# Will this change to a Trainium2 kernel pass its check?

The kernel runs 3 model parts in a row (gte, moonl, ernie) on the 8 cores of one Trainium2 chip. It is written with Tile and Bass and kept as a source tree under src/, which a build step joins into one file. The check builds it, runs it in the instruction-level simulator with the race detector on, and compares the outputs with a reference. The source before the change passes.

## The change

~~~diff
--- a/src/common/exchange.py
+++ b/src/common/exchange.py
@@ -2,7 +2,8 @@
 ARMS = 128
 SENT = 16
 FIRST_BITS = {1: 16, 2: 16, 3: 16, 4: 8, 5: 8, 6: 8, 7: 8}
-FIRST_GOT = sum(FIRST_BITS.values())
+FIRST_GOT_BY_DIE = [sum(n for r, n in FIRST_BITS.items() if r // 4 == d) for d in range(2)]
+FIRST_GOT = sum(FIRST_GOT_BY_DIE)
 GOT = 16
 def to_all(k, dst, src, arrived, sent, kind, pattern, **sizes):
     k.nc.gpsimd.remote_dma_broadcast_einops(dst, src, remote_sem=arrived, local_sem=sent, sizes=sizes or None, **{kind: pattern})
@@ -25,13 +26,16 @@
     first = PhysicalAddress.from_phys(logical_to_physical_core_id(arm.logical - arm.logical % 8))
     return first, get_dma_mask_from_physical(arm.pa.phys, first.phys)
 def to_first(k, slots, src, arrived):
+    pair = arrived if isinstance(arrived, tuple) else (arrived,)
+    gains = FIRST_GOT_BY_DIE if len(pair) > 1 else [FIRST_GOT]
     for arm in k.nc.gpsimd.switch_core_id(n=ARMS):
         r = arm.logical % 8
         if r:
             first, mask = route_to_first(arm)
             assert mask.bit_count() == FIRST_BITS[r], (arm.logical, mask)
-            k.nc.gpsimd.remote_dma(slots[r], src, remote_sem=arrived, local_sem=k.s.sent, pid=first.pnc, routing_id=first.rid, dma_engine_mask=mask)
-            k.nc.gpsimd.sem_inc(arrived, FIRST_GOT)
+            k.nc.gpsimd.remote_dma(slots[r], src, remote_sem=pair[r // 4 % len(pair)], local_sem=k.s.sent, pid=first.pnc, routing_id=first.rid, dma_engine_mask=mask)
+            for sem, n in zip(pair, gains):
+                k.nc.gpsimd.sem_inc(sem, n)
         if r == 0 or FIRST_BITS[r] < SENT:
             k.nc.gpsimd.sem_inc(k.s.sent, SENT - FIRST_BITS.get(r, 0))
 
--- a/src/common/fill.py
+++ b/src/common/fill.py
@@ -9,6 +9,8 @@
     def __call__(self, n):
         for _ in range(n):
             self.taken += next(self.steps, self) is not self
+    def beat(self, i, every):
+        self(i % every == every - 1)
     def to(self, n):
         self(n - self.taken)
     def rest(self):
--- a/src/common/sems.py
+++ b/src/common/sems.py
@@ -8,11 +8,11 @@
     "mtd", "op", "gt", "up", "ga", "hd", "dn", "pt", "su",
     "ro", "mt8", "mtp", "mtc", "lt", "la", "lx", "lz", "ltt", "rk", "rq", "qx", "lp", "kn", "ke", "qo_d", "qo_a", "ko", "rx", "y1", "y3",
     "fh", "fg", "fa", "fd", "fp", "fs", "mz",
-    "kp", "kev_a", "kev_d", "eq", "er", "erp", "es", "em", "emp", "ew", "ev", "en", "eo", "er2", "er3", "ex", "eg", "eh", "ed", "ef", "ey",
+    "kp", "kev_a", "kev_d", "ep", "er", "em", "ew", "en", "er3", "ex", "eh", "ed", "ef", "ey",
     "rwp", "rw", "rwa",
-    "hi", "xa", "xx1", "xp1_1", "xp1_2", "xp1_3", "l0", "xk", "xl", "xn", "xr", "xm", "xx2", "xp2_1", "xp2_2", "xp2_3", "l1", "xf1", "xp3_1", "xp3_2", "xp3_3", "xo", "xh", "x2A", "xf", "sent",
-    "s_mix", "s_x1", "s_part", "s_lat", "s_mmix", "s_h2", "s_mpart", "s_f1", "s_f2",
-    "done0", "done1", "done2",
+    "hi", "xa", "xx1", "xp1_1", "xp1_2", "xp1_3", "l0", "xk", "xl", "xn", "xr", "xm", "xx2", "xp2_1", "xp2_2", "xp2_3", "l1", "l1b", "xf1", "xp3_1", "xp3_2", "xp3_3", "xo", "xh", "x2A", "xf", "sent",
+    "s_mix", "s_x1", "s_part", "s_lat", "s_mmix", "s_mpart", "s_f2",
+    "done0", "done1", "done1b", "done2",
 )
 def make(tc):
     s = SimpleNamespace(**{n: tc.alloc_semaphore(n) for n in NAMES})
--- a/src/ernie/attn.py
+++ b/src/ernie/attn.py
@@ -1,6 +1,6 @@
 from src.common.isa import ACT, ALU, AX, spread
 from src.common.stream import landed
-from src.ernie.config import COLS, NK, SCALE, SEQ, SPLIT
+from src.ernie.config import COLS, LESS, MAXIMA, MIXED, NEW_LESS, NK, SCALE, SCORES, SEQ, SPLIT, SUMS
 PARTS = ((6, 0, SPLIT), (7, SPLIT, NK - SPLIT))
 def bank(k, part):
     b, _, n = PARTS[part]
@@ -17,44 +17,46 @@
         pe.matmul(new[:, 8 * j : 8 * j + 8], e.eq6[:, 8, j : j + 1].to_broadcast([128, 128]), q, start=j == 0, stop=j == SEQ - 1)
     for part, (_, first, n) in enumerate(PARTS):
         for t in range(n):
+            k.fill(1)
             for j in range(SEQ):
                 last = pe.matmul(bank(k, part)[:, t, 8 * j : 8 * j + 8], e.kT[:, 11 * j + first + t, :], e.eq6[:, 0:8, j], start=t == 0 and j == 0, stop=t == n - 1 and j == SEQ - 1)
-        last.then_inc(s.es, 1)
+        last.then_inc(s.ep, 1)
     k.fill(6)
     pe.wait_ge(s.em, 4)
-    pe.transpose(k.bank.f32(4, 128, rows=(0, COLS)), e.m1[:], k.c.id_f[:]).then_inc(s.emp, 1)
+    pe.transpose(k.bank.f32(4, 128, rows=(0, COLS)), e.m1[:], k.c.id_f[:]).then_inc(s.ep, 1)
     k.fill(4)
     pe.wait_ge(s.em, 6)
     for part, (_, _, n) in enumerate(PARTS):
-        pe.matmul(bank(k, part), k.c.ones[:COLS, :], spread(e.dg[:], 1, n), start=False, stop=True, skip_group_check=True).then_inc(s.emp, 1)
-    pe.matmul(new, k.c.ones[:COLS, :], e.dg[:], start=False, stop=True, skip_group_check=True).then_inc(s.emp, 1)
+        pe.matmul(bank(k, part), k.c.ones[:COLS, :], spread(e.dg[:], 1, n), start=False, stop=True, skip_group_check=True).then_inc(s.ep, 1)
+    pe.matmul(new, k.c.ones[:COLS, :], e.dg[:], start=False, stop=True, skip_group_check=True).then_inc(s.ep, 1)
     k.fill(5)
     pe.wait_ge(s.ew, 2)
     for t in range(NK):
         last = pe.matmul(k.bank.f32(4, COLS), k.c.ones[:], e.pT[:, t, :], start=t == 0, stop=t == NK - 1)
-    last.then_inc(s.ev, 1)
+    last.then_inc(s.ep, 1)
     for j in range(SEQ):
+        k.fill(1)
         for t in range(NK):
             last = pe.matmul(k.bank.f32(6, COLS)[:, 8 * j : 8 * j + 8], e.vc[:, j, t, :], e.pT[:, t, 8 * j : 8 * j + 8], start=t == 0, stop=t == NK - 1)
-    last.then_inc(s.ev, 1)
-    k.fill(3)
+    last.then_inc(s.ep, 1)
+    k.fill.to(96)
 def act(k):
     act, e, s = k.nc.scalar, k.e, k.s
     for part, (_, first, n) in enumerate(PARTS):
-        act.wait_ge(s.emp, 2 + part)
+        act.wait_ge(s.ep, LESS[part])
         act.activation(e.pT[:, first : first + n, :], bank(k, part), ACT.Exp, scale=SCALE).then_inc(s.ew, 1)
-    act.wait_ge(s.emp, 4)
+    act.wait_ge(s.ep, NEW_LESS)
     act.activation(e.pn[:], k.bank.f32(5, COLS), ACT.Exp, scale=SCALE).then_inc(s.ew, 1)
 def dve(k):
     dve, e, s = k.nc.vector, k.e, k.s
     for part, dst in enumerate((e.m1, e.m2)):
-        dve.wait_ge(s.es, part + 1)
+        dve.wait_ge(s.ep, SCORES[part])
         dve.tensor_reduce(dst[:], bank(k, part).rearrange("p t c -> p c t"), axis=AX.X, op=ALU.max).then_inc(s.em, 1)
     dve.wait_ge(s.em, 1)
     dve.tensor_tensor(e.m1[:], e.m1[:], k.bank.f32(5, COLS), op=ALU.max).then_inc(s.em, 1)
     dve.wait_ge(s.em, 3)
     dve.tensor_tensor(e.m1[:], e.m1[:], e.m2[:], op=ALU.max).then_inc(s.em, 1)
-    dve.wait_ge(s.emp, 1)
+    dve.wait_ge(s.ep, MAXIMA)
     dve.tensor_reduce(e.m3[:], k.bank.f32(4, 128, rows=(0, COLS)), axis=AX.X, op=ALU.max).then_inc(s.em, 1)
     dve.wait_ge(s.em, 5)
     dve.tensor_scalar(e.dg[:], k.c.id[:COLS, :COLS], e.m3[:], -1.0, op0=ALU.mult, op1=ALU.mult).then_inc(s.em, 1)
@@ -63,11 +65,11 @@
     groups = lambda ap: ap.rearrange("p (j g) -> p j g", g=8)
     dve.wait_ge(s.ew, 3)
     dve.tensor_tensor(groups(e.pvn[:]), groups(e.pn[:]), spread(e.qk[:, 9, :], 2, 8), op=ALU.mult).then_inc(s.en, 1)
-    dve.wait_ge(s.ev, 1)
+    dve.wait_ge(s.ep, SUMS)
     dve.tensor_tensor(e.tot[:], k.bank.f32(4, COLS), e.pn[:], op=ALU.add).then_inc(s.en, 1)
     dve.wait_ge(s.en, 2)
     dve.reciprocal(e.tot[:], e.tot[:]).then_inc(s.en, 1)
-    dve.wait_ge(s.ev, 2)
+    dve.wait_ge(s.ep, MIXED)
     dve.tensor_tensor(e.pvn[:], k.bank.f32(6, COLS), e.pvn[:], op=ALU.add).then_inc(s.en, 1)
     dve.wait_ge(s.en, 4)
     dve.tensor_tensor(e.emix[:], e.pvn[:], e.tot[:], op=ALU.mult).then_inc(s.en, 1)
--- a/src/ernie/config.py
+++ b/src/ernie/config.py
@@ -4,4 +4,5 @@
 SPLIT = 6
 FT = 3
 SCALE = 0.088388348
+PROJ, SWAP, SCORES, MAXIMA, LESS, NEW_LESS, SUMS, MIXED, OUT, ROWS, TURNED, GATE, UP, DOWN, TOTAL = 1, 2, (3, 4), 5, (6, 7), 8, 9, 10, 11, 12, 13, 14, 15, 16, 17
 
--- a/src/ernie/mlp.py
+++ b/src/ernie/mlp.py
@@ -2,7 +2,7 @@
 from src.common.exchange import FIRST_GOT
 from src.common.isa import ACT, ALU
 from src.common.stream import landed
-from src.ernie.config import FT
+from src.ernie.config import DOWN, FT, GATE, TOTAL, UP
 def pe(k):
     pe, e, s = k.nc.tensor, k.e, k.s
     for name in ("ewg", "ewu", "ewd"):
@@ -13,25 +13,25 @@
         for f in range(FT):
             for t in range(8):
                 last = pe.matmul(out[:, f], w[:, t, f * 128 : f * 128 + 128], e.h2A[:, t, :], start=t == 0, stop=t == 7)
-        last.then_inc(s.eg, 1)
+        last.then_inc(s.ep, 1)
     pe.wait_ge(s.eh, 2)
     y = k.bank.f32(7, 192).rearrange("p (t n) -> p t n", t=8)
     for m in range(8):
         for f in range(FT):
             last = pe.matmul(y[:, m, :], e.ewd[:, f, m * 128 : m * 128 + 128], e.ehid[:, f, :], start=f == 0, stop=f == FT - 1)
-    last.then_inc(s.ed, 1)
+    last.then_inc(s.ep, 1)
 def act(k):
     act, e, s = k.nc.scalar, k.e, k.s
-    act.wait_ge(s.eg, 1)
+    act.wait_ge(s.ep, GATE)
     act.activation(e.eact[:], k.bank.f32(4, 72), ACT.Silu).then_inc(s.eh, 1)
-    act.wait_ge(s.ed, 1)
+    act.wait_ge(s.ep, DOWN)
     act.copy(e.epart[:], k.bank.f32(7, 192)).then_inc(s.ed, 1)
 def dve(k):
     dve, e, s = k.nc.vector, k.e, k.s
-    dve.wait_ge(s.eg, 2)
+    dve.wait_ge(s.ep, UP)
     dve.wait_ge(s.eh, 1)
     dve.tensor_tensor(e.ehid[:].rearrange("p f n -> p (f n)"), e.eact[:], k.bank.f32(5, 72), op=ALU.mult).then_inc(s.eh, 1)
-    dve.wait_ge(s.ed, 2)
+    dve.wait_ge(s.ed, 1)
     dve.tensor_copy(e.parts[:, 0, :], e.epart[:]).then_inc(s.ef, 1)
 def clear(k):
     k.nc.gpsimd.wait_ge(k.s.ko, 2)
@@ -42,7 +42,7 @@
     k.nc.gpsimd.wait_ge(k.s.ones, 7)
 def pool(k):
     e, s = k.e, k.s
-    k.nc.gpsimd.wait_ge(s.ed, 2)
+    k.nc.gpsimd.wait_ge(s.ed, 1)
     exchange.to_first(k, [e.parts[:, r, :] for r in range(8)], e.epart[:], s.xf)
 def finish_pe(k):
     pe, e, s = k.nc.tensor, k.e, k.s
@@ -50,8 +50,8 @@
     pe.wait_ge(s.xf, FIRST_GOT)
     for r in range(8):
         last = pe.matmul(k.bank.f32(6, 192), k.c.id[:], e.parts[:, r, :], start=r == 0, stop=r == 7)
-    last.then_inc(s.ey, 1)
-    pe.wait_ge(s.ey, 2)
+    last.then_inc(s.ep, 1)
+    pe.wait_ge(s.ey, 1)
     for half in range(2):
         for t in range(4):
             last = pe.transpose(k.bank.bf(4 + half, 512, rows=(0, 24))[:, t * 128 : t * 128 + 128], e.yT[:, 4 * half + t, :], k.c.id[:])
@@ -59,7 +59,7 @@
 def finish_dve(k):
     dve, e, s = k.nc.vector, k.e, k.s
     dve.wait_ge(s.x2A, FIRST_GOT)
-    dve.wait_ge(s.ey, 1)
+    dve.wait_ge(s.ep, TOTAL)
     out = e.yT[:].rearrange("p t (i r) -> p t r i", i=3)
     dve.tensor_tensor(out, k.bank.f32(6, 192).rearrange("p (t r i) -> p t r i", t=8, r=8), e.x2A[:].rearrange("p r (t i) -> p t r i", t=8), op=ALU.add).then_inc(s.ey, 1)
     dve.wait_ge(s.rwp, 4)
--- a/src/ernie/oproj.py
+++ b/src/ernie/oproj.py
@@ -4,6 +4,7 @@
 from src.common.isa import ACT, ALU, cast, spread
 from src.common.norms import act_rstd
 from src.common.stream import landed
+from src.ernie.config import OUT, ROWS, TURNED
 def out(k):
     return k.bank.f32(7, 48).rearrange("p (t n) -> p t n", t=8)
 def pe(k):
@@ -13,22 +14,22 @@
     for m in range(8):
         for g in range(8):
             last = pe.matmul(out(k)[:, m, :], e.ewo[:, g, m * 128 : m * 128 + 128], e.emix[:, g::8], start=g == 0, stop=g == 7)
-    last.then_inc(s.eo, 1)
-    k.fill(18)
+    last.then_inc(s.ep, 1)
+    k.fill(48)
     pe.wait_ge(s.nq, 6)
     for t in range(8):
         last = pe.matmul(k.bank.f32(5, 3), k.c.ones[:], e.esq2[:, t, :], start=t == 0, stop=t == 7)
     last.then_inc(s.ns, 1)
-    k.fill(6)
+    k.fill(24)
     pe.wait_ge(s.no, 7)
     for t in range(8):
         last = pe.transpose(k.bank.bf(4, 1024, rows=(0, 3))[:, t * 128 : t * 128 + 128], e.eh2[:, t, :], k.c.id[:])
-    last.then_inc(s.er2, 1)
-    k.fill.to(192)
+    last.then_inc(s.ep, 1)
+    k.fill.rest()
     pe.wait_ge(s.xh, GOT)
     for t in range(8):
         last = pe.transpose(k.bank.bf(6, 192)[:, 24 * t : 24 * t + 24], e.h2R[:, t * 128 : t * 128 + 128], k.c.id[:24, :24])
-    last.then_inc(s.er2, 1)
+    last.then_inc(s.ep, 1)
 def act(k):
     act, e, s = k.nc.scalar, k.e, k.s
     act.wait_ge(s.ex, 3)
@@ -37,7 +38,7 @@
     act_rstd(k, k.bank.f32(5, 3), 1024, k.c.eps[:, 1:2], 5, e.ers2[:])
 def dve(k):
     dve, e, s = k.nc.vector, k.e, k.s
-    dve.wait_ge(s.eo, 1)
+    dve.wait_ge(s.ep, OUT)
     dve.tensor_copy(e.xoS[:], out(k)[:, :, 3:6]).then_inc(s.ex, 1)
     dve.tensor_tensor(e.ex2[:], out(k)[:, :, 0:3], e.x6[:, 0], op=ALU.add).then_inc(s.ex, 1)
     dve.wait_ge(s.ex, 2)
@@ -51,11 +52,11 @@
     dve.tensor_tensor(e.eh2[:], e.exg2[:], spread(e.ers2[:], 1, 8), op=ALU.mult).then_inc(s.no, 1)
 def dve_rows(k):
     dve, e, s = k.nc.vector, k.e, k.s
-    dve.wait_ge(s.er2, 1)
+    dve.wait_ge(s.ep, ROWS)
     dve.tensor_copy(e.hrow[:], k.bank.bf(4, 1024, rows=(0, 3))).then_inc(s.er3, 1)
 def dve_all(k):
     dve, e, s = k.nc.vector, k.e, k.s
-    dve.wait_ge(s.er2, 2)
+    dve.wait_ge(s.ep, TURNED)
     dve.tensor_copy(e.h2A[:].rearrange("p t n -> p (t n)"), k.bank.bf(6, 192)).then_inc(s.er3, 1)
 def pool(k):
     pool, e, s = k.nc.gpsimd, k.e, k.s
--- a/src/ernie/qkv.py
+++ b/src/ernie/qkv.py
@@ -2,6 +2,7 @@
 from src.common.isa import ACT, ALU, cast, spread
 from src.common.norms import act_rstd
 from src.common.stream import landed
+from src.ernie.config import PROJ, SWAP
 def act(k):
     act, e, s = k.nc.scalar, k.e, k.s
     act.wait_ge(s.y3, 1)
@@ -23,10 +24,11 @@
         w, first = ((e.ewq, 128 * j), (e.ewk, 0), (e.ewv, 0))[max(0, j - 7)]
         for t in range(8):
             last = pe.matmul(ps[:, j], w[:, t, first : first + 128], e.eh6[:, :, t, :], start=t == 0, stop=t == 7)
-    last.then_inc(s.eq, 1)
+            k.fill.beat(t, 5)
+    last.then_inc(s.ep, 1)
     k.fill(3)
     pe.wait_ge(s.er, 1)
-    pe.matmul(k.bank.f32(5, 54), k.c.swap_f[:], e.qk[:, 0:9].rearrange("p j n -> p (j n)"), start=True, stop=True).then_inc(s.erp, 1)
+    pe.matmul(k.bank.f32(5, 54), k.c.swap_f[:], e.qk[:, 0:9].rearrange("p j n -> p (j n)"), start=True, stop=True).then_inc(s.ep, 1)
     k.fill(2)
 def dve(k):
     dve, e, s = k.nc.vector, k.e, k.s
@@ -35,11 +37,13 @@
     dve.wait_ge(s.ng, 5)
     dve.wait_ge(s.nr, 5)
     dve.tensor_tensor(e.eh6[:], e.exg[:], spread(e.ers[:].rearrange("p (s n) -> p s n", s=2), 2, 8), op=ALU.mult).then_inc(s.no, 1)
-    dve.wait_ge(s.eq, 1)
+def dve_turn(k):
+    dve, e, s = k.nc.vector, k.e, k.s
+    dve.wait_ge(s.ep, PROJ)
     dve.tensor_copy(e.qk[:].rearrange("p j n -> p (j n)"), k.bank.f32(4, 60)).then_inc(s.er, 1)
     dve.wait_ge(s.er, 1)
     dve.tensor_scalar(e.et[:], e.qk[:, 0:9], k.c.ecs[:, 0:1], None, op0=ALU.mult).then_inc(s.er, 1)
     dve.wait_ge(s.er, 2)
-    dve.wait_ge(s.erp, 1)
+    dve.wait_ge(s.ep, SWAP)
     dve.scalar_tensor_tensor(e.eq6[:].rearrange("p j n -> p (j n)"), k.bank.f32(5, 54), k.c.ecs[:, 1:2], e.et[:].rearrange("p j n -> p (j n)"), op0=ALU.mult, op1=ALU.add).then_inc(s.er, 1)
 
--- a/src/moonl/first.py
+++ b/src/moonl/first.py
@@ -24,7 +24,7 @@
 def pool_send(k):
     m, s = k.m, k.s
     k.nc.gpsimd.wait_ge(s.fh, 2)
-    exchange.to_die(k, [(x, m.hF[:, SLOT.index(x)], m.hF[:, OWN], s.xf1) for x in range(1, 4)], s.s_f1)
+    exchange.to_die(k, [(x, m.hF[:, SLOT.index(x)], m.hF[:, OWN], s.xf1) for x in range(1, 4)], s.sent)
 def pool_clear(k):
     k.nc.gpsimd.wait_ge(k.s.op, 1)
     k.nc.gpsimd.memset(k.m.mwd[:, 5], 0.0).then_inc(k.s.mz, 1)
@@ -45,6 +45,7 @@
     for f in range(len(HIDDEN)):
         for i in range(8):
             last = pe.matmul(out[:, i], m.mwd[:, f, i * 128 : i * 128 + 128], m.fhid[:, f, :], start=f == 0 and i == 0, stop=f == len(HIDDEN) - 1 and i == 7)
+        k.fill(1)
     last.then_inc(s.fd, 1)
     k.fill(24)
 def act(k):
--- a/src/moonl/oproj.py
+++ b/src/moonl/oproj.py
@@ -48,5 +48,5 @@
 def pool(k):
     first.pool_send(k)
     k.nc.gpsimd.wait_ge(k.s.no, 5)
-    exchange.to_die(k, [(x, k.m.h2[:, x], k.m.h2[:, 0], k.s.xx2) for x in range(1, 4)], k.s.s_h2)
+    exchange.to_die(k, [(x, k.m.h2[:, x], k.m.h2[:, 0], k.s.xx2) for x in range(1, 4)], k.s.sent)
 
--- a/src/moonl/plan.py
+++ b/src/moonl/plan.py
@@ -1,6 +1,6 @@
 from src.common.arena import ACTS, ACTS_END, END, KB, LAND, LAND_END, W1, W2, W3, stack
 from src.common.isa import BF, F32, P
-KEEP = stack(LAND + 16 * KB, LAND_END, ("land1", (64, 8, 1024), BF), ("latA", (P, 8, 2, 64), BF), ("krA", (96, 8, 64), BF), ("qA", (96, 8, 128), BF))
+KEEP = stack(LAND + 16 * KB, LAND_END, ("land1", (64, 4, 1024), BF), ("land1b", (64, 4, 1024), BF), ("latA", (P, 8, 2, 64), BF), ("krA", (96, 8, 64), BF), ("qA", (96, 8, 128), BF))
 MLP = {**stack(W1, W2, ("mwd", (P, 6, 1024), BF)), **stack(W2, W3, ("mwg", (P, 8, 704), BF), ("mwu", (P, 8, 704), BF))}
 OUT = stack(W3 + 34 * KB, END, ("mwo", (P, 8, 1024), BF))
 IN = stack(W3, W3 + 34 * KB, ("wq9", (P, 9, 12, 128), BF), ("wkv", (P, 8, 288), BF), ("lift", (P, 2, 2, 128), BF), ("tab", (64, 2, 16), BF), ("tab8", (64, 2, 8, 16), BF))
--- a/src/moonl/rows.py
+++ b/src/moonl/rows.py
@@ -1,4 +1,7 @@
 from src.common import exchange
+from src.common.exchange import FIRST_GOT_BY_DIE
+def landing(k, r):
+    return (k.m.land1, k.m.land1b)[r // 4][:, r % 4, :]
 def half(k, x):
     return k.bank.bf(2 + x, 512, rows=(0, 64))
 def pe(k):
@@ -19,9 +22,15 @@
     dve, m, s = k.nc.vector, k.m, k.s
     dve.wait_ge(s.rw, 3)
     dve.wait_ge(s.rwa, 1)
-    dve.tensor_copy(m.land1[:, 0, :], m.mrows[:]).then_inc(s.rw, 1)
+    dve.tensor_copy(landing(k, 0), m.mrows[:]).then_inc(s.rw, 1)
 def pool(k):
     k.nc.gpsimd.wait_ge(k.s.rw, 3)
     k.nc.gpsimd.wait_ge(k.s.rwa, 1)
-    exchange.to_first(k, [k.m.land1[:, r, :] for r in range(8)], k.m.mrows[:], k.s.l1)
+    exchange.to_first(k, [landing(k, r) for r in range(8)], k.m.mrows[:], (k.s.l1, k.s.l1b))
+def pool_done(k):
+    pool, s = k.nc.gpsimd, k.s
+    pool.wait_ge(s.rw, 4)
+    for arrived, n, done in ((s.l1, FIRST_GOT_BY_DIE[0], s.done1), (s.l1b, FIRST_GOT_BY_DIE[1], s.done1b)):
+        pool.wait_ge(arrived, n)
+        pool.sem_inc(done, 1)
 
--- a/src/schedule.py
+++ b/src/schedule.py
@@ -38,9 +38,8 @@
     items += [gate(s.s_lat, 4 * SENT), gate(s.mz, 1)] + m_loads.down_w(k) + e_loads.key_value_w(k)
     items += [gate(s.kev_a, 8), gate(s.kev_d, 9)] + e_loads.queries(k)
     items += [gate(s.s_mmix, SENT)] + values
-    out = e_loads.out_w(k)
-    items += [gate(s.s_f1, 3 * SENT), gate(s.s_h2, 3 * SENT)] + out[:2]
-    items += [gate(s.s_f2, 4 * SENT)] + out[2:] + e_loads.gate_w(k) + e_loads.down_w(k) + e_loads.up_w(k)
+    items += [gate(s.s_f2, 4 * SENT)] + e_loads.out_w(k)
+    items += e_loads.gate_w(k) + e_loads.up_w(k) + e_loads.down_w(k)
     return items
 def sp(k):
     nc, s = k.nc, k.s
@@ -78,14 +77,11 @@
     m_oproj.pool(k)
     m_first.pool(k)
     e_oproj.pool(k)
-    m_mlp.pool(k, (0, 1))
+    m_mlp.pool(k, (0, 1, 2))
     e_mlp.pool(k)
-    m_mlp.pool(k, (2,))
     m_rows.pool(k)
-    nc.gpsimd.wait_ge(s.rw, 4)
-    nc.gpsimd.wait_ge(s.l1, FIRST_GOT)
-    nc.gpsimd.sem_inc(s.done1, 1)
-    for sem, sends in ((s.s_mpart, 3), (s.s_f1, 3), (s.s_f2, 4), (s.sent, 7)):
+    m_rows.pool_done(k)
+    for sem, sends in ((s.s_mpart, 3), (s.s_f2, 4), (s.sent, 13)):
         nc.gpsimd.wait_ge(sem, sends * SENT)
 def pe(k):
     k.pid_pe = k.nc.tensor.partition_id()
@@ -117,7 +113,6 @@
     e_attn.pe(k)
     e_oproj.pe(k)
     e_mlp.pe(k)
-    k.fill.rest()
     m_rows.pe(k)
     e_mlp.finish_pe(k)
 def act(k):
@@ -139,12 +134,10 @@
     e_qkv.act(k)
     m_mlp.act_up(k, (0,))
     e_attn.act(k)
-    m_mlp.act_up(k, (1,))
+    m_mlp.act_up(k, (1, 2))
     e_oproj.act(k)
-    m_mlp.act_up(k, (2,), back=False)
-    m_mlp.act_parts(k, (0, 1))
+    m_mlp.act_parts(k, (0, 1, 2))
     e_mlp.act(k)
-    m_mlp.act_parts(k, (2,))
     m_rows.act(k)
     e_mlp.finish_act(k)
 def dve(k):
@@ -164,13 +157,13 @@
     m_oproj.dve(k)
     m_first.dve(k)
     e_qkv.dve(k)
+    m_mlp.dve_up(k, (0,))
+    e_qkv.dve_turn(k)
     e_attn.dve(k)
-    m_mlp.dve_up(k, (0,))
     e_attn.dve_mix(k)
+    m_mlp.dve_up(k, (1, 2))
     e_oproj.dve(k)
-    m_mlp.dve_up(k, (1,))
     e_oproj.dve_rows(k)
-    m_mlp.dve_up(k, (2,))
     e_oproj.dve_all(k)
     e_mlp.dve(k)
     m_mlp.dve_sum(k, (0, 1, 2))
@@ -185,15 +178,18 @@
     s = k.s
     k.ga, k.ma = g_attn.describe(k), m_attn.describe(k)
     placed = [t[:] for part in (k.c, k.g, k.m, k.e) for t in vars(part).values()] + [k.bank.all[:]]
-    rows = {s.done0: k.g.land0[:], s.done1: k.m.land1[:]}
+    rows = {s.done0: k.g.land0[:], s.done1: k.m.land1[:], s.done1b: k.m.land1b[:]}
     done = {(sem, 1): [t] for sem, t in rows.items()} | {(s.done2, 2): [t for t in placed if all(t.tensor.name != r.tensor.name for r in rows.values())]}
     with tc.tile_critical(name="layers", done=done):
         for program in (sp, pool, pe, act, dve):
             program(k)
     out = outs[0][:, :].rearrange("(j r) d -> j r d", r=8)
+    out1 = outs[1][:, :].rearrange("(i r) d -> i r d", r=8)
     with tc.If(k.pid == 0):
-        nc.sync.dma_start(out[16:80], k.g.land0[0:64])
-        nc.sync.dma_start(out[0:16], k.g.land0[64:80])
-        nc.sync.dma_start(outs[1][:, :].rearrange("(i r) d -> i r d", r=8), k.m.land1[:])
+        for r in range(8):
+            nc.sync.dma_start(out[16:80, r], k.g.land0[0:64, r])
+            nc.sync.dma_start(out[0:16, r], k.g.land0[64:80, r])
+        for r in range(8):
+            nc.sync.dma_start(out1[:, r], m_rows.landing(k, r))
     nc.scalar.dma_start(outs[2][:, :], k.e.erows[:])
 
~~~

## Review

The diff reorders the vector, scalar and Pool programs in src/schedule.py and splits src/ernie/qkv.py's dve. What order do the sp, pool and pe programs have before the change?

~~~text
$ cat -n src/schedule.py | sed -n '44,123p'
44	    return items
45	def sp(k):
46	    nc, s = k.nc, k.s
47	    first = g_loads.inputs(k) + g_loads.out_w(k) + g_loads.gate_w(k)
48	    stream.issue(k, first, window=sems.RING)
49	    k.pid = nc.sync.partition_id()
50	    rest = loads(k)
51	    k.at = stream.places(first + rest)
52	    stream.issue(k, rest, len(first))
53	    nc.sync.wait_ge(s.rw, 2)
54	    nc.sync.wait_ge(s.l0, FIRST_GOT)
55	    nc.sync.nop().then_inc(s.done0, 1)
56	def pool(k):
57	    nc, s = k.nc, k.s
58	    consts.pool(k)
59	    g_qkv.pool_fill(k)
60	    g_qkv.pool(k, k.g.wkh, k.g.wk, "wk")
61	    g_turn.pool(k)
62	    g_qkv.pool(k, k.g.wqh, k.g.wq, "wq")
63	    exchange.hello(k)
64	    consts.pool_loads(k)
65	    attention.pool(k, k.ga)
66	    g_attn.pool(k)
67	    g_oproj.pool(k)
68	    m_reorder.pool(k)
69	    m_first.pool_clear(k)
70	    g_mlp.pool(k)
71	    m_inp.pool(k)
72	    m_proj.pool(k)
73	    m_lift.pool(k)
74	    g_rows.pool(k)
75	    attention.pool(k, k.ma)
76	    e_mlp.clear(k)
77	    m_attn.pool(k)
78	    m_oproj.pool(k)
79	    m_first.pool(k)
80	    e_oproj.pool(k)
81	    m_mlp.pool(k, (0, 1))
82	    e_mlp.pool(k)
83	    m_mlp.pool(k, (2,))
84	    m_rows.pool(k)
85	    nc.gpsimd.wait_ge(s.rw, 4)
86	    nc.gpsimd.wait_ge(s.l1, FIRST_GOT)
87	    nc.gpsimd.sem_inc(s.done1, 1)
88	    for sem, sends in ((s.s_mpart, 3), (s.s_f1, 3), (s.s_f2, 4), (s.sent, 7)):
89	        nc.gpsimd.wait_ge(sem, sends * SENT)
90	def pe(k):
91	    k.pid_pe = k.nc.tensor.partition_id()
92	    k.nc.tensor.wait_ge(k.s.ones, 1)
93	    warm.keep(k, 6, 7)
94	    g_turn.pe(k, (0, 1, 2))
95	    g_turn.pe_biases(k)
96	    g_qkv.pe(k, 0)
97	    g_turn.pe(k, (3, 4))
98	    g_turn.pe_tables(k)
99	    g_qkv.pe(k, 1)
100	    g_qkv.pe(k, 2)
101	    g_qkv.pe_values(k)
102	    g_attn.pe(k, k.ga)
103	    g_turn.pe_own(k)
104	    params.pe(k)
105	    g_oproj.pe(k)
106	    g_mlp.pe(k)
107	    m_inp.pe(k)
108	    m_proj.pe(k)
109	    g_rows.pe(k)
110	    e_keys.pe(k)
111	    m_lift.pe(k)
112	    m_attn.pe(k, k.ma)
113	    m_oproj.pe(k)
114	    k.fill.give(m_mlp.steps(k))
115	    m_first.pe(k)
116	    e_qkv.pe(k)
117	    e_attn.pe(k)
118	    e_oproj.pe(k)
119	    e_mlp.pe(k)
120	    k.fill.rest()
121	    m_rows.pe(k)
122	    e_mlp.finish_pe(k)
123	def act(k):
~~~

Those lines showed the PE order: line 114 hands m_mlp.steps to k.fill, with rest at line 120; by the diff, fill calls stand in m_first.pe and in the pe of e_qkv, e_attn and e_oproj; sp, pool and pe came in full, act's body did not. The called name m_mlp.steps points on: what does src/moonl/mlp.py do per step, and which waits sit in steps?

~~~text
$ cat -n src/moonl/mlp.py | sed -n '1,60p'
1	from src.common import exchange, mlp, norms
2	from src.common.exchange import GOT
3	from src.common.isa import ALU
4	from src.moonl.config import CFG
5	G0, D0, P0 = 6, 4, 3
6	def steps(k):
7	    pe, m, s = k.nc.tensor, k.m, k.s
8	    pe.wait_ge(s.no, 5)
9	    pe.wait_ge(s.xx2, 3 * GOT)
10	    for g in range(len(CFG.GROUPS)):
11	        yield from mlp.up_steps(k, CFG, m.h2[:], m.mwg, m.mwu, g, G0)
12	    yield from mlp.down_steps(k, CFG, m.mhid, m.mwd, G0)
13	def act_up(k, groups, back=True):
14	    k.nc.scalar.preload_act_table(CFG.FUNC)
15	    for g in groups:
16	        mlp.up_act(k, CFG, k.m.mact, g, G0)
17	    if back:
18	        k.nc.scalar.preload_act_table_set(norms.TABLES)
19	def act_parts(k, runs):
20	    for j in runs:
21	        mlp.part_act(k, CFG, k.m.mpart, j, D0)
22	def dve_up(k, groups):
23	    for g in groups:
24	        mlp.up_dve(k, CFG, k.m.mact, k.m.mhid, g, G0)
25	def dve_sum(k, runs):
26	    m, s = k.m, k.s
27	    mlp.sum_dve(k, CFG, m.x2[:].rearrange("p t n -> p (t n)"), m.mrecv, m.mu[:], (s.xp2_1, s.xp2_2, s.xp2_3), 3, runs)
28	def dve_last(k):
29	    dve, m, s = k.nc.vector, k.m, k.s
30	    dve.wait_ge(s.su, 6)
31	    dve.wait_ge(s.dn, D0 + 4)
32	    dve.tensor_tensor(m.y1T[:].rearrange("p t n -> p (t n)"), mlp.out(k, CFG, 0), m.mu[:], op=ALU.add).then_inc(s.y1, 1)
33	def pool(k, runs):
34	    m, s = k.m, k.s
35	    for j in runs:
36	        x = CFG.ORDER[j]
37	        k.nc.gpsimd.wait_ge(s.pt, P0 + j + 1)
38	        exchange.to_die(k, [(x, m.mrecv[:, x - 1], m.mpart[:, x - 1], (s.xp2_1, s.xp2_2, s.xp2_3)[x - 1])], s.s_mpart)
~~~

Lines 6-12 of src/moonl/mlp.py yield from mlp.up_steps and mlp.down_steps, imported from src/common; counts start at G0 6, D0 4, P0 3, and the banks were not shown. The import points to src/common/mlp.py: where does it yield, which waits does it place on the PE, and which banks do up and down use?

~~~text
$ cat -n src/common/mlp.py | sed -n '1,75p'
1	from src.common.isa import ALU
2	SLOTS = 4
3	def bank(k, cfg, b, j):
4	    n = SLOTS * cfg.TOK
5	    return k.bank.f32(b, n, at=j * n)
6	def whole(k, cfg, b, g):
7	    return k.bank.f32(b, len(cfg.GROUPS[g]) * SLOTS * cfg.TOK)
8	def out(k, cfg, slot):
9	    return k.bank.f32(cfg.DOWN + slot, cfg.KT * cfg.TOK)
10	def up_steps(k, cfg, xp, wg, wu, g, g0):
11	    pe, s = k.nc.tensor, k.s
12	    if g >= 2:
13	        pe.wait_ge(s.hd, g0 + g - 1)
14	    for w, b, sem in ((wg, g % 2, s.gt), (wu, 2 + g % 2, s.up)):
15	        for j, f in enumerate(cfg.GROUPS[g]):
16	            first = cfg.TILES[f]
17	            dst = bank(k, cfg, b, j).rearrange("p (s n) -> p s n", s=SLOTS)
18	            for t in range(cfg.KT):
19	                last = pe.matmul(dst, w[:, t, first : first + 128], xp[:, :, t, :], start=t == 0, stop=t == cfg.KT - 1)
20	                if t == cfg.KT - 1 and f == cfg.GROUPS[g][-1]:
21	                    last.then_inc(sem, 1)
22	                yield
23	def up_act(k, cfg, buf, g, g0):
24	    act, s = k.nc.scalar, k.s
25	    src = whole(k, cfg, g % 2, g)
26	    act.wait_ge(s.gt, g0 + g + 1)
27	    if g >= 2:
28	        act.wait_ge(s.hd, g0 + g - 1)
29	    act.activation(buf[:, g % 2, : src.shape[1]], src, cfg.FUNC).then_inc(s.ga, 1)
30	def up_dve(k, cfg, buf, hid, g, g0):
31	    dve, s = k.nc.vector, k.s
32	    src, tiles = whole(k, cfg, 2 + g % 2, g), cfg.GROUPS[g]
33	    dve.wait_ge(s.up, g0 + g + 1)
34	    dve.wait_ge(s.ga, g0 + g + 1)
35	    dst = hid[:, tiles[0] : tiles[-1] + 1, :].rearrange("p m n -> p (m n)")
36	    dve.tensor_tensor(dst, buf[:, g % 2, : src.shape[1]], src, op=ALU.mult).then_inc(s.hd, 1)
37	def down_steps(k, cfg, hid, wd, g0):
38	    pe, s = k.nc.tensor, k.s
39	    for slot in cfg.ORDER:
40	        ps = out(k, cfg, slot)
41	        for g, tiles in enumerate(cfg.GROUPS):
42	            if slot == cfg.ORDER[0]:
43	                pe.wait_ge(s.hd, g0 + (max(g + 1, len(cfg.GROUPS) - 1) if cfg.DOWN < 4 else g + 1))
44	            for f in tiles:
45	                for m in range(cfg.KT):
46	                    last = pe.matmul(ps[:, m * cfg.TOK : (m + 1) * cfg.TOK], wd[:, f, m * 128 : (m + 1) * 128], hid[:, f, slot * cfg.TOK : (slot + 1) * cfg.TOK],
47	                                     start=f == 0 and m == 0, stop=f == len(cfg.TILES) - 1 and m == cfg.KT - 1)
48	                    if f == len(cfg.TILES) - 1 and m == cfg.KT - 1:
49	                        last.then_inc(s.dn, 1)
50	                    yield
51	def part_act(k, cfg, part, j, d0):
52	    act, s = k.nc.scalar, k.s
53	    x = cfg.ORDER[j]
54	    act.wait_ge(s.dn, d0 + j + 1)
55	    act.copy(part[:, x - 1], out(k, cfg, x)).then_inc(s.pt, 1)
56	def sum_dve(k, cfg, x, recv, u, arrived, u0, runs=range(SLOTS - 1)):
57	    dve, s = k.nc.vector, k.s
58	    for j in runs:
59	        slot = cfg.ORDER[j]
60	        dve.wait_ge(arrived[slot - 1], 16)
61	        if j:
62	            dve.wait_ge(s.su, u0 + j)
63	        dve.tensor_tensor(u, u if j else x, recv[:, slot - 1], op=ALU.add).then_inc(s.su, 1)
~~~

src/common/mlp.py showed it: yield at lines 22 and 50; PE waits on hd at lines 13 and 43; up banks g%2 and 2+g%2; up_dve waits for up at line 33. The diff puts dve_up(0) ahead of dve_turn, which raises er, so the fills before the er wait matter. How many does src/moonl/first.py hold?

~~~text
$ cat -n src/moonl/first.py | sed -n '1,75p'
1	from src.common import exchange
2	from src.common.exchange import GOT
3	from src.common.isa import ALU, BF, spread
4	from src.common.norms import TABLES
5	from src.common.stream import landed
6	from src.moonl.config import CFG, FIRST, HIDDEN
7	SLOT = (1, 0, 2, 3)
8	OWN = SLOT.index(0)
9	N = 8 * FIRST
10	COLS = len(SLOT) * FIRST
11	def normed(k):
12	    return k.m.hF[:, :, 0 : N // 2].bitcast(BF).rearrange("p b (t n) -> p b t n", t=8)
13	def residual(k):
14	    return k.m.hF[:, :, N // 2 : N // 2 + N]
15	def down(k):
16	    return k.bank.f32(6, 8 * COLS).rearrange("p (m b n) -> p b m n", m=8, b=len(SLOT))
17	def columns(ap):
18	    return ap.rearrange("p (t n) -> p t n", t=8)
19	def dve_copy(k):
20	    k.nc.vector.tensor_copy(columns(residual(k)[:, OWN]), k.m.x2[:, :, 0:FIRST]).then_inc(k.s.fh, 1)
21	def dve_norm(k):
22	    m, s = k.m, k.s
23	    k.nc.vector.tensor_tensor(normed(k)[:, OWN], m.xg2[:, :, 0:FIRST], spread(m.rs2[:, 0:FIRST], 1, 8), op=ALU.mult).then_inc(s.fh, 1)
24	def pool_send(k):
25	    m, s = k.m, k.s
26	    k.nc.gpsimd.wait_ge(s.fh, 2)
27	    exchange.to_die(k, [(x, m.hF[:, SLOT.index(x)], m.hF[:, OWN], s.xf1) for x in range(1, 4)], s.s_f1)
28	def pool_clear(k):
29	    k.nc.gpsimd.wait_ge(k.s.op, 1)
30	    k.nc.gpsimd.memset(k.m.mwd[:, 5], 0.0).then_inc(k.s.mz, 1)
31	def pe(k):
32	    pe, m, s = k.nc.tensor, k.m, k.s
33	    for name in ("mwg", "mwu", "mwd"):
34	        landed(k, pe, name)
35	    pe.wait_ge(s.fh, 2)
36	    pe.wait_ge(s.xf1, 3 * GOT)
37	    for w, b in ((m.mwg, 4), (m.mwu, 5)):
38	        out = k.bank.f32(b, len(HIDDEN) * COLS).rearrange("p (f b n) -> p f b n", f=len(HIDDEN), b=len(SLOT))
39	        for f, first in enumerate(HIDDEN):
40	            for t in range(8):
41	                last = pe.matmul(out[:, f], w[:, t, first : first + 128], normed(k)[:, :, t, :], start=t == 0, stop=t == 7)
42	        last.then_inc(s.fg, 1)
43	    pe.wait_ge(s.fa, 2)
44	    out = k.bank.f32(6, 8 * COLS).rearrange("p (m c) -> p m c", m=8)
45	    for f in range(len(HIDDEN)):
46	        for i in range(8):
47	            last = pe.matmul(out[:, i], m.mwd[:, f, i * 128 : i * 128 + 128], m.fhid[:, f, :], start=f == 0 and i == 0, stop=f == len(HIDDEN) - 1 and i == 7)
48	    last.then_inc(s.fd, 1)
49	    k.fill(24)
50	def act(k):
51	    act, m, s = k.nc.scalar, k.m, k.s
52	    act.preload_act_table(CFG.FUNC)
53	    act.wait_ge(s.fg, 1)
54	    act.activation(m.fact[:], k.bank.f32(4, len(HIDDEN) * COLS), CFG.FUNC).then_inc(s.fa, 1)
55	    act.preload_act_table_set(TABLES)
56	def dve(k):
57	    dve, m, s = k.nc.vector, k.m, k.s
58	    dve.wait_ge(s.fg, 2)
59	    dve.wait_ge(s.fa, 1)
60	    dve.tensor_tensor(m.fhid[:].rearrange("p f c -> p (f c)"), m.fact[:], k.bank.f32(5, len(HIDDEN) * COLS), op=ALU.mult).then_inc(s.fa, 1)
61	    dve.wait_ge(s.fd, 1)
62	    dve.tensor_copy(m.fpart[:].rearrange("p b (m n) -> p b m n", m=8), down(k)).then_inc(s.fp, 1)
63	    for j, x in enumerate((0, 1)):
64	        b = SLOT.index(x)
65	        dve.tensor_tensor(columns(m.fu[:, j]), columns(residual(k)[:, b]), down(k)[:, b], op=ALU.add).then_inc(s.fs, 1)
66	    flat = lambda ap: ap.rearrange("p j n -> p (j n)")
67	    for x in range(1, 4):
68	        dve.wait_ge(s.fs, x + 1)
69	        dve.wait_ge((s.xp3_1, s.xp3_2, s.xp3_3)[x - 1], 2 * GOT if x == 3 else GOT)
70	        out = k.e.x6[:].rearrange("p j t n -> p (j t n)") if x == 3 else flat(m.fu[:])
71	        dve.tensor_tensor(out, flat(m.fu[:]), flat(m.frecv[:, x - 1]), op=ALU.add).then_inc(s.y3 if x == 3 else s.fs, 1)
72	def pool(k):
73	    m, s = k.m, k.s
74	    k.nc.gpsimd.wait_ge(s.fp, 1)
75	    two, three = SLOT.index(2), SLOT.index(3)
~~~

src/moonl/first.py holds k.fill(24) at line 49; the diff adds one fill per HIDDEN entry in the loop of line 45, whose length those lines do not give. Where are GROUPS, HIDDEN, TILES, KT, DOWN and ORDER set, how does k.fill count, and where else in src/ is k.fill called?

~~~text
$ grep -rnE 'k\.fill|class Fill|self\.(steps|taken)|(GROUPS|HIDDEN|TILES|KT|DOWN|ORDER|FIRST|TOK)\b *=|SimpleNamespace\(.*(GROUPS|TILES)|ORDER=|GROUPS=|^NK|^FIRST' src
src/gte/config.py:3:KT = 6
src/gte/config.py:4:TOK = 80
src/gte/config.py:5:HIDDEN = [128 * f for f in range(6)]
src/gte/config.py:6:GROUPS = [(f,) for f in range(6)]
src/gte/config.py:9:TILES = ((0, 1, 2), (3, 4), (5, 6, 7))
src/gte/config.py:10:CFG = SimpleNamespace(KT=KT, TOK=TOK, TILES=HIDDEN, GROUPS=GROUPS, FUNC=FUNC, DOWN=4, ORDER=(1, 2, 3, 0))
src/gte/attn.py:36:    return SimpleNamespace(tiles=TILES, t=5, slots=2, m0=0, t0=0, h0=0, scores=scores, scores_t=scores_t, values=values, bank_m=bank_m, bank_t=bank_t,
src/gte/loads.py:3:ORDER = (1, 2, 3, 4, 0)
src/ernie/config.py:3:NK = 11
src/ernie/attn.py:23:    k.fill(6)
src/ernie/attn.py:26:    k.fill(4)
src/ernie/attn.py:31:    k.fill(5)
src/ernie/attn.py:40:    k.fill(3)
src/ernie/qkv.py:17:    k.fill(6)
src/ernie/qkv.py:27:    k.fill(3)
src/ernie/qkv.py:30:    k.fill(2)
src/ernie/oproj.py:17:    k.fill(18)
src/ernie/oproj.py:22:    k.fill(6)
src/ernie/oproj.py:27:    k.fill.to(192)
src/ernie/keys.py:2:GROUPS = [list(range(g, min(g + 4, 66))) for g in range(0, 66, 4)]
src/moonl/first.py:49:    k.fill(24)
src/moonl/config.py:3:KT, TOK = 8, 64
src/moonl/config.py:4:HIDDEN = [128 * f for f in range(5)] + [576]
src/moonl/config.py:5:GROUPS = [(0, 1), (2, 3), (4, 5)]
src/moonl/config.py:6:FIRST = 3
src/moonl/config.py:10:CFG = SimpleNamespace(KT=KT, TOK=TOK, TILES=HIDDEN, GROUPS=GROUPS, FUNC=FUNC, DOWN=0, ORDER=(1, 3, 2, 0))
src/moonl/plan.py:22:FIRST = stack(ATT["mix"][0] + KB, ACTS_END, ("hF", (P, 4, 36), F32), ("frecv", (P, 3, 2, 24), BF), ("fact", (P, 72), F32), ("fhid", (P, 6, 12), BF), ("fpart", (P, 4, 24), BF), ("fu", (P, 2, 24), F32))
src/moonl/plan.py:23:FIRST_END = FIRST["fu"][0] + 192
src/moonl/inp.py:6:TILES = [0, 1, 2, 3, 4, 5, 0, 1]
src/schedule.py:114:    k.fill.give(m_mlp.steps(k))
src/schedule.py:120:    k.fill.rest()
src/common/fill.py:4:class Fill:
src/common/fill.py:8:        self.steps, self.taken = steps, 0
src/common/fill.py:11:            self.taken += next(self.steps, self) is not self
src/common/fill.py:13:        self(n - self.taken)
src/common/fill.py:15:        run(self.steps)
src/common/exchange.py:4:FIRST_BITS = {1: 16, 2: 16, 3: 16, 4: 8, 5: 8, 6: 8, 7: 8}
src/common/exchange.py:5:FIRST_GOT = sum(FIRST_BITS.values())
~~~

GROUPS are three pairs, HIDDEN has 6 entries, KT is 8, DOWN is 0 (src/moonl/config.py); fill calls came out in full. Per src/common/mlp.py a group is 2*2*8 = 32 steps; m_first now fills 6+24 = 30. Next, the merged and renamed semaphores: which lines in src/ still use the dropped names, sent, ed, ey, or land1?

~~~text
$ grep -rnE '\bs\.(sent|eq|erp|es|emp|ev|eo|er2|eg|ed|ey|s_f1|s_f2|s_h2|l1|done1)\b|land1\b|\.ey\b' src
src/ernie/mlp.py:16:        last.then_inc(s.eg, 1)
src/ernie/mlp.py:22:    last.then_inc(s.ed, 1)
src/ernie/mlp.py:25:    act.wait_ge(s.eg, 1)
src/ernie/mlp.py:27:    act.wait_ge(s.ed, 1)
src/ernie/mlp.py:28:    act.copy(e.epart[:], k.bank.f32(7, 192)).then_inc(s.ed, 1)
src/ernie/mlp.py:31:    dve.wait_ge(s.eg, 2)
src/ernie/mlp.py:34:    dve.wait_ge(s.ed, 2)
src/ernie/mlp.py:45:    k.nc.gpsimd.wait_ge(s.ed, 2)
src/ernie/mlp.py:53:    last.then_inc(s.ey, 1)
src/ernie/mlp.py:54:    pe.wait_ge(s.ey, 2)
src/ernie/mlp.py:62:    dve.wait_ge(s.ey, 1)
src/ernie/mlp.py:64:    dve.tensor_tensor(out, k.bank.f32(6, 192).rearrange("p (t r i) -> p t r i", t=8, r=8), e.x2A[:].rearrange("p r (t i) -> p t r i", t=8), op=ALU.add).then_inc(s.ey, 1)
src/ernie/attn.py:22:        last.then_inc(s.es, 1)
src/ernie/attn.py:25:    pe.transpose(k.bank.f32(4, 128, rows=(0, COLS)), e.m1[:], k.c.id_f[:]).then_inc(s.emp, 1)
src/ernie/attn.py:29:        pe.matmul(bank(k, part), k.c.ones[:COLS, :], spread(e.dg[:], 1, n), start=False, stop=True, skip_group_check=True).then_inc(s.emp, 1)
src/ernie/attn.py:30:    pe.matmul(new, k.c.ones[:COLS, :], e.dg[:], start=False, stop=True, skip_group_check=True).then_inc(s.emp, 1)
src/ernie/attn.py:35:    last.then_inc(s.ev, 1)
src/ernie/attn.py:39:    last.then_inc(s.ev, 1)
src/ernie/attn.py:44:        act.wait_ge(s.emp, 2 + part)
src/ernie/attn.py:46:    act.wait_ge(s.emp, 4)
src/ernie/attn.py:51:        dve.wait_ge(s.es, part + 1)
src/ernie/attn.py:57:    dve.wait_ge(s.emp, 1)
src/ernie/attn.py:66:    dve.wait_ge(s.ev, 1)
src/ernie/attn.py:70:    dve.wait_ge(s.ev, 2)
src/ernie/qkv.py:26:    last.then_inc(s.eq, 1)
src/ernie/qkv.py:29:    pe.matmul(k.bank.f32(5, 54), k.c.swap_f[:], e.qk[:, 0:9].rearrange("p j n -> p (j n)"), start=True, stop=True).then_inc(s.erp, 1)
src/ernie/qkv.py:38:    dve.wait_ge(s.eq, 1)
src/ernie/qkv.py:43:    dve.wait_ge(s.erp, 1)
src/ernie/oproj.py:16:    last.then_inc(s.eo, 1)
src/ernie/oproj.py:26:    last.then_inc(s.er2, 1)
src/ernie/oproj.py:31:    last.then_inc(s.er2, 1)
src/ernie/oproj.py:40:    dve.wait_ge(s.eo, 1)
src/ernie/oproj.py:54:    dve.wait_ge(s.er2, 1)
src/ernie/oproj.py:58:    dve.wait_ge(s.er2, 2)
src/ernie/oproj.py:64:    exchange.to_partner(k, e.xoR[:], e.xoS[:], s.xo, s.sent)
src/ernie/oproj.py:66:    exchange.to_all(k, e.h2R[:], e.hrow[:], s.xh, s.sent, "repeat", "R i n -> S (R i) n")
src/moonl/first.py:27:    exchange.to_die(k, [(x, m.hF[:, SLOT.index(x)], m.hF[:, OWN], s.xf1) for x in range(1, 4)], s.s_f1)
src/moonl/first.py:77:                        (3, m.frecv[:, 2, 0], m.fpart[:, three], s.xp3_3), (3, m.frecv[:, 2, 1], m.fpart[:, two], s.xp3_3)], s.s_f2)
src/moonl/rows.py:22:    dve.tensor_copy(m.land1[:, 0, :], m.mrows[:]).then_inc(s.rw, 1)
src/moonl/rows.py:26:    exchange.to_first(k, [k.m.land1[:, r, :] for r in range(8)], k.m.mrows[:], k.s.l1)
(52 lines in all)
~~~

The diff also drops the gates on s_f1 and s_h2 ahead of e_loads.out_w and swaps up_w and down_w behind gate_w. Which stacks do ewo, ewg, ewu, ewd, hF and h2 take, and which lines place or load them?

~~~text
$ grep -rnE '"(ewo|ewg|ewu|ewd|hF|h2|h2A|mpart|mhid)"|^(W[0-9]|ACTS|ACTS_END|END|LAND|LAND_END|KB)\b|ATT\b|FIRST_END|(ewo|ewg|ewu|ewd)\b.*(load|piece|part|Load)' src
src/gte/plan.py:11:ATT = stack(
src/gte/plan.py:23:PLAN = {**KEEP, **MLP, **WO, **IN, **ATT, **OWN, **ACT}
src/ernie/mlp.py:8:    for name in ("ewg", "ewu", "ewd"):
src/ernie/plan.py:7:QUERIES = stack(W0, W0 + 22 * KB, ("ewq", (P, 8, 1024), BF), ("ewu", (P, 8, 384), BF))
src/ernie/plan.py:8:GATE = stack(W0 + 22 * KB, W1, ("ewg", (P, 8, 384), BF))
src/ernie/plan.py:10:SMALL = stack(W2 + 22 * KB, W3, ("ewk", (P, 8, 128), BF), ("ewv", (P, 8, 128), BF), ("ewd", (P, 3, 1024), BF), ("hrow", (3, 1024), BF))
src/ernie/plan.py:11:OUT = stack(W3 + 34 * KB, END, ("ewo", (P, 8, 1024), BF))
src/ernie/plan.py:13:ACTS = stack(
src/ernie/plan.py:14:    moonl.FIRST_END, ACTS_END,
src/ernie/plan.py:17:    ("emix", (P, 48), BF), ("xoS", (P, 8, 3), F32), ("ex2", (P, 8, 3), F32), ("esq2", (P, 8, 3), BF), ("exg2", (P, 8, 3), F32), ("ers2", (P, 3), F32), ("eh2", (P, 8, 3), BF), ("h2A", (P, 8, 24), BF),
src/ernie/plan.py:20:ROWS = stack(moonl.ACT["mhid"][0], moonl.ACT["mpart"][0], ("erows", (24, 1024), BF))
src/ernie/loads.py:15:    return pieces("ewd", k.e.ewd[:], by_row(k, "ernie_w_down"), 3)
src/ernie/loads.py:19:    return pieces("ewo", k.e.ewo[:], by_row(k, "ernie_w_o"), 2)
src/ernie/loads.py:21:    return pieces("ewg", k.e.ewg[:], by_row(k, "ernie_w_gate"), 4)
src/ernie/loads.py:23:    return pieces("ewu", k.e.ewu[:], by_row(k, "ernie_w_up"), 4)
src/ernie/oproj.py:11:    landed(k, pe, "ewo")
src/moonl/plan.py:8:ATT = stack(
src/moonl/plan.py:17:    ("mixR", (64, 8, 128), BF), ("x2", (P, 8, 64), F32), ("xg2", (P, 8, 64), F32), ("rs2", (P, 64), F32), ("h2", (P, 4, 8, 64), BF),
src/moonl/plan.py:18:    ("mact", (P, 2, 512), F32), ("mhid", (P, 6, 256), BF), ("mpart", (P, 3, 512), BF), ("mrecv", (P, 3, 512), BF), ("y1T", (P, 8, 64), BF),
src/moonl/plan.py:20:LATE = {**stack(ACT["xg2"][0], ACT["rs2"][0], ("mu", (P, 512), F32)), **stack(ACT["mact"][0], ACT["mhid"][0], ("mrows", (64, 1024), BF)),
src/moonl/plan.py:21:        **stack(ACT["mpart"][0], ACT["mrecv"][0], ("sq2", (P, 8, 64), BF)), **stack(ACT["mrecv"][0], ACT["y1T"][0], ("mixT", (P, 8, 64), BF))}
src/moonl/plan.py:22:FIRST = stack(ATT["mix"][0] + KB, ACTS_END, ("hF", (P, 4, 36), F32), ("frecv", (P, 3, 2, 24), BF), ("fact", (P, 72), F32), ("fhid", (P, 6, 12), BF), ("fpart", (P, 4, 24), BF), ("fu", (P, 2, 24), F32))
src/moonl/plan.py:23:FIRST_END = FIRST["fu"][0] + 192
src/moonl/plan.py:24:PLAN = {**KEEP, **MLP, **OUT, **IN, **ATT, **ACT, **LATE, **FIRST}
src/common/arena.py:3:KB = 1024
src/common/arena.py:5:LAND, LAND_END = 21 * KB, 58 * KB
src/common/arena.py:6:ACTS, ACTS_END = 58 * KB, 97 * KB
src/common/arena.py:7:W0, W1, W2, W3, END = 97 * KB, 125 * KB, 137 * KB, 171 * KB, 223 * KB + 512
~~~

src/ernie/plan.py put ewo at W3+34 KB to END, and src/moonl/plan.py put hF and h2 in activation stacks, so that load touches neither. The list of old semaphore names was cut at 40 of 52 lines, so sent stays open. First the deadlock question: where do the fills and the er wait stand in src/ernie/qkv.py?

~~~text
$ cat -n src/ernie/qkv.py | sed -n '1,46p'
1	from src.common.consts import col
2	from src.common.isa import ACT, ALU, cast, spread
3	from src.common.norms import act_rstd
4	from src.common.stream import landed
5	def act(k):
6	    act, e, s = k.nc.scalar, k.e, k.s
7	    act.wait_ge(s.y3, 1)
8	    act.activation(e.esq[:], e.x6[:], ACT.Square).then_inc(s.nq, 1)
9	    act.wait_ge(s.ns, 7)
10	    act_rstd(k, k.bank.f32(7, 6), 1024, k.c.eps[:, 1:2], 4, e.ers[:])
11	def pe(k):
12	    pe, e, s = k.nc.tensor, k.e, k.s
13	    pe.wait_ge(s.nq, 5)
14	    for t in range(8):
15	        last = pe.matmul(k.bank.f32(7, 6).rearrange("p (s n) -> p s n", s=2), k.c.ones[:], e.esq[:, :, t, :], start=t == 0, stop=t == 7)
16	    last.then_inc(s.ns, 1)
17	    k.fill(6)
18	    for name in ("ewk", "ewv", "ewq"):
19	        landed(k, pe, name)
20	    pe.wait_ge(s.no, 6)
21	    ps = k.bank.f32(4, 60).rearrange("p (j s n) -> p j s n", j=10, s=2)
22	    for j in range(10):
23	        w, first = ((e.ewq, 128 * j), (e.ewk, 0), (e.ewv, 0))[max(0, j - 7)]
24	        for t in range(8):
25	            last = pe.matmul(ps[:, j], w[:, t, first : first + 128], e.eh6[:, :, t, :], start=t == 0, stop=t == 7)
26	    last.then_inc(s.eq, 1)
27	    k.fill(3)
28	    pe.wait_ge(s.er, 1)
29	    pe.matmul(k.bank.f32(5, 54), k.c.swap_f[:], e.qk[:, 0:9].rearrange("p j n -> p (j n)"), start=True, stop=True).then_inc(s.erp, 1)
30	    k.fill(2)
31	def dve(k):
32	    dve, e, s = k.nc.vector, k.e, k.s
33	    dve.wait_ge(s.y3, 1)
34	    dve.tensor_tensor(e.exg[:], e.x6[:], spread(cast(col(k, "ernie_g_a"), 3), 1, 2), op=ALU.mult).then_inc(s.ng, 1)
35	    dve.wait_ge(s.ng, 5)
36	    dve.wait_ge(s.nr, 5)
37	    dve.tensor_tensor(e.eh6[:], e.exg[:], spread(e.ers[:].rearrange("p (s n) -> p s n", s=2), 2, 8), op=ALU.mult).then_inc(s.no, 1)
38	    dve.wait_ge(s.eq, 1)
39	    dve.tensor_copy(e.qk[:].rearrange("p j n -> p (j n)"), k.bank.f32(4, 60)).then_inc(s.er, 1)
40	    dve.wait_ge(s.er, 1)
41	    dve.tensor_scalar(e.et[:], e.qk[:, 0:9], k.c.ecs[:, 0:1], None, op0=ALU.mult).then_inc(s.er, 1)
42	    dve.wait_ge(s.er, 2)
43	    dve.wait_ge(s.erp, 1)
44	    dve.scalar_tensor_tensor(e.eq6[:].rearrange("p j n -> p (j n)"), k.bank.f32(5, 54), k.c.ecs[:, 1:2], e.et[:].rearrange("p j n -> p (j n)"), op0=ALU.mult, op1=ALU.add).then_inc(s.er, 1)
~~~

The er wait is at line 28 of src/ernie/qkv.py; ahead of it stand fills of 6 (line 17), 3 (line 27) and one per j from the new beat at t=4, so 30+6+10+3 = 49, past 32: no cycle there. The merged send counts give the pattern: which lines in src/ use sent, l1, done1 or land1 outside those printed?

~~~text
$ grep -rnE 's\.sent\b|sent=|\bsent\)|gate\(|land1\b|FIRST_GOT|s\.l1\b|done1\b|isinstance|def (landed|places|issue)|preload_act_table' src
src/gte/mlp.py:24:    act.preload_act_table(CFG.FUNC)
src/gte/mlp.py:27:    act.preload_act_table_set(norms.TABLES)
src/ernie/mlp.py:2:from src.common.exchange import FIRST_GOT
src/ernie/mlp.py:50:    pe.wait_ge(s.xf, FIRST_GOT)
src/ernie/mlp.py:61:    dve.wait_ge(s.x2A, FIRST_GOT)
src/ernie/oproj.py:64:    exchange.to_partner(k, e.xoR[:], e.xoS[:], s.xo, s.sent)
src/ernie/oproj.py:66:    exchange.to_all(k, e.h2R[:], e.hrow[:], s.xh, s.sent, "repeat", "R i n -> S (R i) n")
src/moonl/first.py:52:    act.preload_act_table(CFG.FUNC)
src/moonl/first.py:55:    act.preload_act_table_set(TABLES)
src/moonl/mlp.py:14:    k.nc.scalar.preload_act_table(CFG.FUNC)
src/moonl/mlp.py:18:        k.nc.scalar.preload_act_table_set(norms.TABLES)
src/moonl/rows.py:22:    dve.tensor_copy(m.land1[:, 0, :], m.mrows[:]).then_inc(s.rw, 1)
src/moonl/rows.py:26:    exchange.to_first(k, [k.m.land1[:, r, :] for r in range(8)], k.m.mrows[:], k.s.l1)
src/moonl/plan.py:3:KEEP = stack(LAND + 16 * KB, LAND_END, ("land1", (64, 8, 1024), BF), ("latA", (P, 8, 2, 64), BF), ("krA", (96, 8, 64), BF), ("qA", (96, 8, 128), BF))
src/schedule.py:4:from src.common.exchange import FIRST_GOT, SENT
src/schedule.py:35:    items += [gate(s.s_mix, 2 * SENT)] + m_loads.latent(k)
src/schedule.py:36:    items += [gate(s.s_x1, 3 * SENT)] + m_loads.out_w(k) + m_loads.gate_up_w(k)
src/schedule.py:37:    items += [gate(s.s_part, 3 * SENT), gate(s.dn, 4)] + e_loads.keys(k)
src/schedule.py:38:    items += [gate(s.s_lat, 4 * SENT), gate(s.mz, 1)] + m_loads.down_w(k) + e_loads.key_value_w(k)
src/schedule.py:39:    items += [gate(s.kev_a, 8), gate(s.kev_d, 9)] + e_loads.queries(k)
src/schedule.py:40:    items += [gate(s.s_mmix, SENT)] + values
src/schedule.py:42:    items += [gate(s.s_f1, 3 * SENT), gate(s.s_h2, 3 * SENT)] + out[:2]
src/schedule.py:43:    items += [gate(s.s_f2, 4 * SENT)] + out[2:] + e_loads.gate_w(k) + e_loads.down_w(k) + e_loads.up_w(k)
src/schedule.py:54:    nc.sync.wait_ge(s.l0, FIRST_GOT)
src/schedule.py:86:    nc.gpsimd.wait_ge(s.l1, FIRST_GOT)
src/schedule.py:87:    nc.gpsimd.sem_inc(s.done1, 1)
src/schedule.py:88:    for sem, sends in ((s.s_mpart, 3), (s.s_f1, 3), (s.s_f2, 4), (s.sent, 7)):
src/schedule.py:125:    k.nc.scalar.preload_act_table_set("natural_log_exp_and_others")
src/schedule.py:188:    rows = {s.done0: k.g.land0[:], s.done1: k.m.land1[:]}
src/schedule.py:197:        nc.sync.dma_start(outs[1][:, :].rearrange("(i r) d -> i r d", r=8), k.m.land1[:])
src/common/stream.py:5:def gate(sem, count):
src/common/stream.py:7:def places(items):
src/common/stream.py:12:def issue(k, items, i=0, window=WINDOW):
src/common/stream.py:23:def landed(k, engine, name):
src/common/exchange.py:5:FIRST_GOT = sum(FIRST_BITS.values())
src/common/exchange.py:11:    to_all(k, k.c.hello[:], k.c.zero[0:16, 0:16], k.s.hi, k.s.sent, "repeat", "R p f -> S p R f")
src/common/exchange.py:12:def to_partner(k, dst, src, arrived, sent):
src/common/exchange.py:17:def to_die(k, moves, sent):
src/common/exchange.py:33:            k.nc.gpsimd.remote_dma(slots[r], src, remote_sem=arrived, local_sem=k.s.sent, pid=first.pnc, routing_id=first.rid, dma_engine_mask=mask)
src/common/exchange.py:34:            k.nc.gpsimd.sem_inc(arrived, FIRST_GOT)
(69 lines in all)
~~~

Those lines showed s.sent used as a send counter, and the printed src/schedule.py lines wait on it at line 88 alone; 29 of 69 lines were cut. The pattern did not name s_mpart; done1 showed at lines 87 and 188 of src/schedule.py, both in the diff. The diff moves m_rows.pe off k.fill.rest and act_parts earlier: what orders its writes to banks 2 and 3 after part_act's reads?

~~~text
$ cat -n src/moonl/rows.py | sed -n '1,27p'
1	from src.common import exchange
2	def half(k, x):
3	    return k.bank.bf(2 + x, 512, rows=(0, 64))
4	def pe(k):
5	    pe, m, s = k.nc.tensor, k.m, k.s
6	    pe.wait_ge(s.pt, 6)
7	    pe.wait_ge(s.y1, 1)
8	    for x in range(2):
9	        for t in range(4):
10	            last = pe.transpose(half(k, x)[:, t * 128 : t * 128 + 128], m.y1T[:, 4 * x + t, :], k.c.id[:])
11	        last.then_inc(s.rwp, 1)
12	def act(k):
13	    k.nc.scalar.wait_ge(k.s.rwp, 3)
14	    k.nc.scalar.copy(k.m.mrows[:, 512:1024], half(k, 1)).then_inc(k.s.rwa, 1)
15	def dve(k):
16	    k.nc.vector.wait_ge(k.s.rwp, 2)
17	    k.nc.vector.tensor_copy(k.m.mrows[:, 0:512], half(k, 0)).then_inc(k.s.rw, 1)
18	def dve_land(k):
19	    dve, m, s = k.nc.vector, k.m, k.s
20	    dve.wait_ge(s.rw, 3)
21	    dve.wait_ge(s.rwa, 1)
22	    dve.tensor_copy(m.land1[:, 0, :], m.mrows[:]).then_inc(s.rw, 1)
23	def pool(k):
24	    k.nc.gpsimd.wait_ge(k.s.rw, 3)
25	    k.nc.gpsimd.wait_ge(k.s.rwa, 1)
26	    exchange.to_first(k, [k.m.land1[:, r, :] for r in range(8)], k.m.mrows[:], k.s.l1)
~~~

Line 6 of src/moonl/rows.py waits for pt 6 before bank 2 or 3 is written, so the part_act copies stay ahead. The diff removes two gates and swaps ewu with ewd in the load list, so places and windows shift. How do gate, places, issue and landed in src/common/stream.py derive semaphore and count?

~~~text
$ cat -n src/common/stream.py | sed -n '1,40p'
1	from src.common.sems import RING
2	WINDOW = 6
3	def load(name, dst, src):
4	    return (name, dst, src)
5	def gate(sem, count):
6	    return (None, sem, count)
7	def places(items):
8	    at = {}
9	    for i, (name, _, _) in enumerate(x for x in items if x[0]):
10	        at.setdefault(name, []).append(i)
11	    return at
12	def issue(k, items, i=0, window=WINDOW):
13	    sp, ring = k.nc.sync, k.s.ring
14	    for name, a, b in items:
15	        if name is None:
16	            sp.wait_ge(a, b)
17	            continue
18	        for j in (i - RING, i - window):
19	            if j >= 0 and (j == i - window or window < RING):
20	                sp.wait_ge(ring[j % RING], 16 * (j // RING + 1))
21	        sp.dma_start(a, b).then_inc(ring[i % RING], 16)
22	        i += 1
23	def landed(k, engine, name):
24	    for i in k.at[name][-RING:]:
25	        engine.wait_ge(k.s.ring[i % RING], 16 * (i // RING + 1))
26	def pieces(name, dst, src, tiles):
27	    n = dst.shape[1]
28	    return [load(name, dst[:, t : min(t + tiles, n)], src[:, t : min(t + tiles, n)]) for t in range(0, n, tiles)]
29	def by_row(k, name):
30	    return k.ins[name][:, :].rearrange("(t p) n -> p t n", p=128)
~~~

src/common/stream.py counts loads alone for places (line 9) and issue waits for the earlier load of the same ring slot (lines 18-20), so shifts stay consistent. Open from the diff: Silu in e_mlp.act now follows back=True, and to_first tests isinstance tuple. What does lib say of table loads and of the semaphore type?

~~~text
$ grep -rnE 'def preload_act_table|def alloc_semaphore|class Semaphore|class SemaphoreHandle|class \w*Sem\w*\(|insert_act_table|InstLoadActFuncSet\(|def .*act_table_load|MAX_SEM\w* *=|SEM\w*MAX\w* *=' lib/concourse
(library or docs, not printed)
~~~

lib/concourse showed SemaphoreHandle as a plain class, so a lone handle stays outside the tuple branch, and act_sets.py says that in a Bass kernel Bacc.insert_act_table_loads adds a load where an instruction calls for a function missing from the set sure to be loaded by then. Unseen: the tile offsets around mhid and the cut rows of two lists. Does the changed kernel pass the check?

## Verdict

1. The change takes fill steps earlier, puts dve_up(0) before dve_turn, merges PE counters into ep and sends into sent, splits land1, drops two load gates.
2. Deadlock weighs most: dve_up(0) needs up 7, step 32 (2*2*8 per group, src/common/mlp.py 14-22), while PE waits for er, raised behind it. Fills before that wait: 6+24 in m_first, 6+10+3 in qkv = 49. No cycle.
3. Step 65 waits for hd 7. Fills reach 49+2+11 = 62, then fill(6) crosses it, after er, hence after dve_up(0). fill.to(96) ends the up steps; the down steps need hd 8 and 9, raised by dve_up(1, 2) before e_oproj.dve, from steps already issued. No cycle.
4. ep rises on PE in program order, and the constants 1 to 17 match the order of the increments in e_qkv.pe, e_attn.pe, e_oproj.pe and e_mlp's pe and finish_pe.
5. Down uses banks 0-3; line 43 waits for hd first. m_rows.pe rewrites banks 2 and 3 after pt 6.
6. l1 gets 3*16 = 48, l1b 4*8 = 32, waited for separately. sent needs 7+3+3 = 13 sends; the printed schedule waits on it at the end.
7. ewo lies at W3+34 KB, apart from hF and h2; s_f2 follows fp and fd, so mwo has likely been read. places ignores gates.
8. Still open, weighed low: exact offsets near mhid, cut grep rows.

Forecast: passes.

## The check

~~~text
tile_stack_gte_moonl_ernie.py: 45 modules, 1893 lines
Relative error of output 0 in the simulator: 3.685e-03
Relative error of output 1 in the simulator: 6.470e-03
Relative error of output 2 in the simulator: 8.159e-03
1 passed
~~~

## What the pass rests on

The check printed 1 passed, with relative errors from 3.685e-03 to 8.159e-03. The heaviest risk was the vector engine standing in dve_up(0) while PE waits for er. Does the kernel stop once fewer than 32 fill steps stand ahead of that er wait?

The fill of 24 in m_first.pe carries 24 of the 32 matmul steps of group 0 ahead of the er wait in e_qkv.pe. dve_up(0) now stands before dve_turn and waits for up 7, which step 32 raises. Without the 24, the fills ahead of the er wait are 6+6+10+3 = 25, short of 32. The vector engine then waits for up, raised later on PE, while PE waits for er, raised by dve_turn behind dve_up(0). Neither can go on, so the run should deadlock.

~~~diff
--- a/src/moonl/first.py
+++ b/src/moonl/first.py
@@ -47,7 +47,6 @@
             last = pe.matmul(out[:, i], m.mwd[:, f, i * 128 : i * 128 + 128], m.fhid[:, f, :], start=f == 0 and i == 0, stop=f == len(HIDDEN) - 1 and i == 7)
         k.fill(1)
     last.then_inc(s.fd, 1)
-    k.fill(24)
 def act(k):
     act, m, s = k.nc.scalar, k.m, k.s
     act.preload_act_table(CFG.FUNC)
~~~

Likely a deadlock of the run: PE should wait for semaphore er at 1 and the vector engine for semaphore up at 7, likely on each of the 8 cores, with no race reported first.

~~~text
tile_stack_gte_moonl_ernie.py: 45 modules, 1892 lines
E   concourse.bass_interp.DeadlockException: Deadlock detected!
Core 0 deadlocked waiting for Sem184 (ex), sem=0 is_ge 1 in I-4050
Core 0 deadlocked waiting for Sem242 (DMAHW0_88), sem=0 is_ge 16 in I-9112:  SP DMACopy wait:S[DMAHW0_88]>=16 out=[dt.bfloat16@out_0_set+2304:[[6144, 16], [1, 768]]] in=[dt.bfloat16@timed_kernel/land0_111_set+395520:[[6144, 16], [1, 768]]] queue=qSPDynamicHW mode=Copy oob_is_err=True cce_op=AluOpType.bypass single_packet=False ant_dge_precooked=True  update:S[DMAHW0_88]+=16 layer=timed_kernel
Core 0 deadlocked waiting for Sem141 (up), sem=6 is_ge 7 in I-9021
Core 0 deadlocked waiting for Sem179 (er), sem=0 is_ge 1 in I-7875
Core 0 deadlocked waiting for Sem178 (ep), sem=1 is_ge 6 in I-8717
(cores stuck: [0, 1, 2, 3, 4, 5, 6, 7]; every core's waits and its program are in check.log)
1 failed
~~~

## Why

The vector engine now runs dve_up(0) before e_qkv.dve_turn, so it waits for up 7 before it raises er. PE brings semaphore up to 7 with fill step 32, and it waits for er 1 in src/ernie/qkv.py. In the version that passed, 6+24 fills in src/moonl/first.py and 6+10+3 in src/ernie/qkv.py, 49 steps, stand ahead of that er wait. With only the 24 removed, 25 stand there, and the run deadlocked: up at 6 waiting for 7, er at 0 waiting for 1. The runs do not isolate the merged ep and sent counts, the split of land1 or the dropped gates. Here the order held with step 32 ahead of the er wait (33 steps there before the change, 49 after) and failed with 25 there and the up wait ahead of the raise of er.

Read before the verdict: src/schedule.py:44-123, src/moonl/mlp.py:1-60, src/common/mlp.py:1-75, src/moonl/first.py:1-75, src/ernie/qkv.py:1-46, src/moonl/rows.py:1-27, src/common/stream.py:1-40.
